# Will this change to a Trainium2 kernel pass its check?

The kernel runs 3 model parts in a row (gemma1b, dsv2, olmo1) on the 8 cores of one Trainium2 chip. It is written with Tile and Bass and kept as a source tree under src/, which a build step joins into one file. The check builds it, runs it in the instruction-level simulator with the race detector on, and compares the outputs with a reference. The source before the change passes.

## The change

~~~diff
--- a/src/common/setup.py
+++ b/src/common/setup.py
@@ -1,7 +1,7 @@
 import numpy as np
 from concourse import bass, mybir
 from src.common.arena import BF16, F32, WEIGHT, half
-from src.common.consts import ALU, EPS, FAR, GAINS, LATER, ROWS
+from src.common.consts import ALU, FAR, GAINS, LATER, LOG_EXP, ROWS
 from src.common import tables
 I32 = mybir.dt.int32
 AT = WEIGHT + 138496
@@ -24,6 +24,7 @@
     return t
 def load_first(nc, ins, c, t):
     nc.scalar.dma_start(c.ident32[:], t.tables[:, 0:128])
+    nc.scalar.preload_act_table_set(LOG_EXP)
     for name, (first, rows, _, _) in GAINS.items():
         if first < LATER:
             nc.scalar.dma_start(t.grow[first : first + rows, :], ins[name].rearrange("(r d) -> r d", d=128))
@@ -55,14 +56,9 @@
             dve.up(nc.vector.tensor_scalar(c.gain[:, at : at + count], got[:, at - first : at - first + count], added, factor, ALU.add, ALU.mult))
 def fill_first(nc, lanes, arena, c, t):
     b = arena.banks
-    uses = [c.eps, c.ident, c.ones, c.ident32, c.gain, c.cos1, c.sin1, c.cosq, c.sinq, t.grow, t.own, t.query, b[0], b[2]]
+    uses = [c.ident, c.gain, c.cos1, c.sin1, c.cosq, c.sinq, t.grow, t.own, t.query, b[0], b[2]]
     with lanes.section("setup", uses) as s:
         pe, act, dve = s.pe, s.act, s.dve
-        nc.vector.memset(c.ones[:], 1.0)
-        for i, value in enumerate(EPS):
-            nc.vector.memset(c.eps[:, i : i + 1], value)
-        ident = dve.up(nc.vector.tensor_copy(c.ident[:], c.ident32[:]))
-        nc.tensor.wait_ge(dve.sem, ident)
         rows = pe.up(nc.tensor.transpose(half(b[0])[:, 0:LATER], t.grow[:LATER, :], c.ident[:LATER, :LATER]))
         for i in range(2):
             last = nc.tensor.transpose(half(b[2])[:, 64 * i : 64 * i + 48], t.own[:48, i, :], c.ident[:48, :48])
--- a/src/common/softmax.py
+++ b/src/common/softmax.py
@@ -1,15 +1,20 @@
 from src.common.consts import ACT, ALU
 LOW = -3.0e38
-def rows(nc, s, bank, mask, masked, p, normed, st, ready, scale=1.0):
+def exps(nc, s, groups, scale=1.0):
     act, dve = s.act, s.dve
-    nc.vector.wait_ge(s.pe.sem, ready)
-    top = dve.up(nc.vector.tensor_tensor_reduce(masked, bank, mask, 1.0, LOW, ALU.add, ALU.max, st[:, 0:1]))
-    nc.vector.wait_ge(dve.sem, top)
-    top = dve.up(nc.vector.tensor_scalar(st[:, 1:2], st[:, 0:1], -scale, None, ALU.mult))
-    nc.scalar.wait_ge(dve.sem, top)
-    got = act.up(nc.scalar.activation(p, masked, ACT.Exp, bias=st[:, 1:2], scale=scale, accum_out=st[:, 2:3]))
-    nc.vector.wait_ge(act.sem, got)
-    inv = dve.up(nc.vector.reciprocal(st[:, 3:4], st[:, 2:3]))
-    nc.vector.wait_ge(dve.sem, inv)
-    return dve.up(nc.vector.tensor_scalar(normed, p, st[:, 3:4], None, ALU.mult))
+    tops = []
+    for bank, mask, masked, _, st, ready in groups:
+        nc.vector.wait_ge(s.pe.sem, ready)
+        top = dve.up(nc.vector.tensor_tensor_reduce(masked, bank, mask, 1.0, LOW, ALU.add, ALU.max, st[:, 0:1]))
+        nc.vector.wait_ge(dve.sem, top)
+        tops.append(dve.up(nc.vector.tensor_scalar(st[:, 1:2], st[:, 0:1], -scale, None, ALU.mult)))
+    counts = []
+    for (_, _, masked, p, st, _), top in zip(groups, tops):
+        nc.scalar.wait_ge(dve.sem, top)
+        counts.append(act.up(nc.scalar.activation(p, masked, ACT.Exp, bias=st[:, 1:2], scale=scale)))
+    return counts
+def sums(nc, ones, bank, weights, tiles):
+    for k in range(tiles):
+        last = nc.tensor.matmul(bank, ones[:, :], weights(k), start=k == 0, stop=k == tiles - 1)
+    return last
 
--- a/src/dsv2/mix.py
+++ b/src/dsv2/mix.py
@@ -1,16 +1,24 @@
-from src.common import ffn
+from src.common import ffn, softmax
+from src.common.consts import ALU
 from src.dsv2.config import TILES
 def run(env, m):
-    nc, lanes, c, b = env.nc, env.lanes, env.c, env.banks
-    with lanes.section("dsv2.mix", [m.v, m.pt, m.mix, m.wo, m.part, *b[:6]]) as s:
+    nc, c, b = env.nc, env.c, env.banks
+    with env.lanes.section("dsv2.mix", [m.v, m.pt, m.inv, m.mix, m.wo, m.part, c.ones, *b[:7]]) as s:
         pe, dve = s.pe, s.dve
-        ready = []
+        for h in range(2):
+            total = softmax.sums(nc, c.ones, b[6][:, 256 * h : 256 * h + 256], lambda k: m.pt[:, h, k, :], 2)
+        total = pe.up(total)
         for h in range(2):
             for k in range(2):
                 last = nc.tensor.matmul(b[h][:, :256], m.v[:, k, 128 * h : 128 * h + 128], m.pt[:, h, k, :], start=k == 0, stop=k == 1)
-            full = pe.up(last)
-            nc.vector.wait_ge(pe.sem, full)
-            ready.append(dve.up(nc.vector.tensor_copy(m.mix[:, h, :], b[h][:, :256])))
+            pe.up(last)
+        nc.vector.wait_ge(pe.sem, total)
+        inv = dve.up(nc.vector.reciprocal(m.inv[:].rearrange("p h q -> p (h q)"), b[6][:, :]))
+        nc.vector.wait_ge(dve.sem, inv)
+        ready = []
+        for h in range(2):
+            nc.vector.wait_ge(pe.sem, total + 1 + h)
+            ready.append(dve.up(nc.vector.tensor_tensor(m.mix[:, h, :], b[h][:, :256], m.inv[:, h, :], ALU.mult)))
         ffn.lower(
             nc, s, b[2:6], range(TILES), 2,
             lambda n, k: m.wo[:, k, 128 * n : 128 * n + 128],
--- a/src/dsv2/plan.py
+++ b/src/dsv2/plan.py
@@ -28,8 +28,8 @@
     "t": (A + 47008, [128, 2, 256], F32),
     "sm": (W + 146688, [128, 4, 256], F32),
     "st": (A + 53888, [128, 16], F32),
-    "p": (W + 138496, [128, 4, 256], F32),
-    "pn": (W + 142592, [128, 4, 256], BF16),
+    "p": (W + 138496, [128, 4, 256], BF16),
+    "inv": (W + 140544, [128, 2, 256], F32),
     "pt": (W + 144640, [128, 2, 2, 256], BF16),
     "part": (A + 37088, [128, 8, 16, 32], BF16),
     "sums": (A + 22848, [128, 8, 16, 32], BF16),
--- a/src/dsv2/scores.py
+++ b/src/dsv2/scores.py
@@ -2,21 +2,22 @@
 from src.common.arena import half
 def run(env, m):
     nc, lanes, c, b = env.nc, env.lanes, env.c, env.banks
-    with lanes.section("dsv2.scores", [m.q, m.kn, m.kr, m.sm, m.p, m.pn, m.pt, m.st, c.mask2, c.ident, *b[:6]]) as s:
+    with lanes.section("dsv2.scores", [m.q, m.kn, m.kr, m.sm, m.p, m.pt, m.st, c.mask2, c.ident, *b[:6]]) as s:
         pe, act, dve = s.pe, s.act, s.dve
-        full = []
+        groups = []
         for i in range(4):
             h, q = i // 2, slice(128 * (i % 2), 128 * (i % 2) + 128)
             nc.tensor.matmul(b[i][:, :256], m.q[:, h, q], m.kn[:, h, :], start=True, stop=False)
-            full.append(pe.up(nc.tensor.matmul(b[i][:, :256], m.q[:, 2, q], m.kr[:, h, :], start=False, stop=True)))
+            full = pe.up(nc.tensor.matmul(b[i][:, :256], m.q[:, 2, q], m.kr[:, h, :], start=False, stop=True))
+            groups.append((b[i][:, :256], c.mask2[:, i % 2, :], m.sm[:, i, :], m.p[:, i, :], m.st[:, 2 * i : 2 * i + 2], full))
+        counts = softmax.exps(nc, s, groups)
         for i in range(4):
             h, at = i // 2, 128 * (i % 2)
-            done = softmax.rows(nc, s, b[i][:, :256], c.mask2[:, i % 2, :], m.sm[:, i, :], m.p[:, i, :], m.pn[:, i, :], m.st[:, 4 * i : 4 * i + 4], full[i])
-            nc.tensor.wait_ge(dve.sem, done)
+            nc.tensor.wait_ge(act.sem, counts[i])
             for k in range(2):
-                last = nc.tensor.transpose(half(b[4 + h])[:, 256 * k + at : 256 * k + at + 128], m.pn[:, i, 128 * k : 128 * k + 128], c.ident[:, :])
+                last = nc.tensor.transpose(half(b[4 + h])[:, 256 * k + at : 256 * k + at + 128], m.p[:, i, 128 * k : 128 * k + 128], c.ident[:, :])
             flipped = pe.up(last)
             if i % 2:
-                nc.scalar.wait_ge(pe.sem, flipped)
-                act.up(nc.scalar.copy(m.pt[:, h, :, :].rearrange("p k q -> p (k q)"), half(b[4 + h])[:, :512]))
+                nc.vector.wait_ge(pe.sem, flipped)
+                dve.up(nc.vector.tensor_copy(m.pt[:, h, :, :].rearrange("p k q -> p (k q)"), half(b[4 + h])[:, :512]))
 
--- a/src/gemma1b/entry.py
+++ b/src/gemma1b/entry.py
@@ -1,32 +1,43 @@
 from concourse import bass
 from src.common import norms
 from src.common.arena import half
-from src.common.consts import ALU, gain
+from src.common.consts import ALU, EPS, gain
 from src.gemma1b.config import OWN, TILES, TURN
 def load(nc, ins, m, pid):
     nc.sync.dma_start(m.xo[:OWN, :], ins["gemma1b_x"].rearrange("(j c) d -> c j d", c=8)[bass.ds(pid, 1), :, :].rearrange("o j d -> (o j) d"))
-def run(env, m):
+def root(env, m):
     nc, lanes, c, b = env.nc, env.lanes, env.c, env.banks
-    with lanes.section("gemma.entry", [m.xo, m.xt, m.sq, m.xg, m.rs, m.hmine, c.ident, c.ones, c.gain, c.eps, b[6], b[7]]) as s:
+    with lanes.section("gemma.root", [m.xo, m.xt, m.sq, m.rs, c.ident, c.ident32, c.ones, c.eps, b[6], b[7]]) as s:
         pe, act, dve = s.pe, s.act, s.dve
+        nc.vector.memset(c.ones[:], 1.0)
+        for i, value in enumerate(EPS):
+            nc.vector.memset(c.eps[:, i : i + 1], value)
+        ident = dve.up(nc.vector.tensor_copy(c.ident[:], c.ident32[:]))
+        nc.tensor.wait_ge(dve.sem, ident)
         for k in range(TILES):
             last = nc.tensor.transpose(half(b[6])[:, 48 * k : 48 * k + 48], m.xo[:OWN, 128 * k : 128 * k + 128], c.ident[:OWN, :OWN])
         own = pe.up(last)
-        nc.vector.wait_ge(pe.sem, own)
-        xt = dve.up(nc.vector.tensor_copy(m.xt[:].rearrange("p n t -> p (n t)"), half(b[6])[:, 0:432]))
-        nc.scalar.wait_ge(dve.sem, xt)
-        sq = act.up(norms.squares(nc, m.sq[:], m.xt[:]))
-        nc.vector.wait_ge(dve.sem, xt)
-        xg = dve.up(nc.vector.tensor_tensor(m.xg[:], m.xt[:], norms.over_tokens(gain(c, "gemma1b_g_a"), OWN), ALU.mult))
+        flat = lambda t: t[:].rearrange("p n t -> p (n t)")
+        nc.scalar.wait_ge(pe.sem, own)
+        sq = act.up(norms.squares(nc, flat(m.sq), half(b[6])[:, 0:432]))
+        nc.vector.wait_ge(act.sem, sq)
+        dve.up(nc.vector.tensor_copy(flat(m.xt), half(b[6])[:, 0:432]))
         nc.tensor.wait_ge(act.sem, sq)
         total = pe.up(norms.total(nc, c.ones, b[7][:, :OWN], lambda k: m.sq[:, k, :], TILES))
-        root = norms.root(nc, s, m.rs[:], b[7][:, :OWN], c.eps[:, 0:1], (pe, total))
-        nc.vector.wait_ge(act.sem, root)
+        norms.root(nc, s, m.rs[:], b[7][:, :OWN], c.eps[:, 0:1], (pe, total))
+def run(env, m):
+    nc, lanes, c = env.nc, env.lanes, env.c
+    with lanes.section("gemma.entry", [m.xt, m.xg, m.rs, m.hmine, c.gain]) as s:
+        dve = s.dve
+        xg = dve.up(nc.vector.tensor_tensor(m.xg[:], m.xt[:], norms.over_tokens(gain(c, "gemma1b_g_a"), OWN), ALU.mult))
         nc.vector.wait_ge(dve.sem, xg)
         halves = lambda ap: ap.rearrange("p n (s t) -> p s n t", s=2)
         for i in range(2):
             got = dve.up(nc.vector.tensor_tensor(m.hmine[:, i, :, :], halves(m.xg[:])[:, i, :, :], norms.over_tiles(m.rs[:, TURN * i : TURN * i + TURN], TILES), ALU.mult))
         nc.vector.wait_ge(dve.sem, got)
-        copies = m.hmine[:, 0:2, :, :].rearrange("p s n t -> p (s n t)").unsqueeze(1).to_broadcast([128, 3, 432])
-        dve.up(nc.vector.tensor_copy(m.hmine[:, 2:8, :, :].rearrange("p (r s) n t -> p r (s n t)", r=3), copies))
+        nc.scalar.wait_ge(dve.sem, got)
+        pair = lambda ap: ap.rearrange("p s n t -> p (s n t)")
+        copies = pair(m.hmine[:, 0:2, :, :]).unsqueeze(1).to_broadcast([128, 2, 432])
+        dve.up(nc.vector.tensor_copy(m.hmine[:, 2:6, :, :].rearrange("p (r s) n t -> p r (s n t)", r=2), copies))
+        s.act.up(nc.scalar.copy(pair(m.hmine[:, 6:8, :, :]), pair(m.hmine[:, 0:2, :, :])))
 
--- a/src/gemma1b/mix.py
+++ b/src/gemma1b/mix.py
@@ -1,15 +1,20 @@
-from src.common import ffn
+from src.common import ffn, softmax
+from src.common.consts import ALU
 from src.gemma1b.config import QUERIES as Q, TILES
 def run(env, m):
     nc, b = env.nc, env.banks
-    with env.lanes.section("gemma.mix", [m.v, m.pt, m.mix, m.wo, m.yhead, b[0], b[1], b[3], *b[4:8]]) as s:
+    with env.lanes.section("gemma.mix", [m.v, m.pt, m.inv, m.mix, m.wo, m.yhead, env.c.ones, *b]) as s:
         ready = []
+        total = s.pe.up(softmax.sums(nc, env.c.ones, b[2][:, :Q], lambda i: m.pt[:, i, :], 3))
+        nc.vector.wait_ge(s.pe.sem, total)
+        inv = s.dve.up(nc.vector.reciprocal(m.inv[:], b[2][:, :Q]))
         for part in range(2):
             for i in range(3):
                 last = nc.tensor.matmul(b[part][:, :Q], m.v[:, i, 128 * part : 128 * part + 128], m.pt[:, i, :], start=i == 0, stop=i == 2)
             full = s.pe.up(last)
             nc.vector.wait_ge(s.pe.sem, full)
-            ready.append(s.dve.up(nc.vector.tensor_copy(m.mix[:, part, :], b[part][:, :Q])))
+            nc.vector.wait_ge(s.dve.sem, inv)
+            ready.append(s.dve.up(nc.vector.tensor_tensor(m.mix[:, part, :], b[part][:, :Q], m.inv[:], ALU.mult)))
         ffn.lower(
             nc, s, b[3:8], range(TILES), 2,
             lambda n, k: m.wo[:, k, 128 * n : 128 * n + 128],
--- a/src/gemma1b/plan.py
+++ b/src/gemma1b/plan.py
@@ -26,8 +26,8 @@
     "qrs": (A + 19008, [128, 192], F32),
     "qt": (A + 19776, [128, 2, 192], BF16),
     "sm": (A + 20544, [128, 2, 384], F32),
-    "p": (A + 23616, [128, 2, 384], F32),
-    "pn": (A + 26688, [128, 2, 384], BF16),
+    "p": (A + 23616, [128, 2, 384], BF16),
+    "inv": (A + 25152, [128, 192], F32),
     "pt": (A + 28224, [128, 3, 192], BF16),
     "st": (A + 29376, [128, 16], F32),
     "mix": (A + 29440, [128, 2, 192], BF16),
--- a/src/gemma1b/scores.py
+++ b/src/gemma1b/scores.py
@@ -4,21 +4,15 @@
 ROWS = 2 * OWN
 def run(env, m):
     nc, lanes, c, b = env.nc, env.lanes, env.c, env.banks
-    uses = [m.qt, m.kvall, m.vt, m.v, m.sm, m.p, m.pn, m.pt, m.st, c.mask1, c.ident, *b[:5]]
+    uses = [m.qt, m.kvall, m.vt, m.v, m.sm, m.p, m.pt, m.st, c.mask1, c.ident, *b[:5]]
     with lanes.section("gemma.scores", uses) as s:
         pe, act, dve = s.pe, s.act, s.dve
         ready = []
+        packed = dve.up(nc.vector.tensor_copy(m.vt[:].rearrange("p n (c t) -> p c n t", c=8), m.kvall[:, :, 2:4, :]))
         for g in range(2):
             for part in range(2):
                 last = nc.tensor.matmul(b[g][:ROWS, :384], m.qt[:, part, ROWS * g : ROWS * g + ROWS], m.kvall[:, :, part, :], start=part == 0, stop=part == 1)
-                if g + part == 0:
-                    env.stream.tick()
             ready.append(pe.up(last))
-        packed = dve.up(nc.vector.tensor_copy(m.vt[:].rearrange("p n (c t) -> p c n t", c=8), m.kvall[:, :, 2:4, :]))
-        done = []
-        for g in range(2):
-            st = m.st[:ROWS, 4 * g : 4 * g + 4]
-            done.append(softmax.rows(nc, s, b[g][:ROWS, :384], c.mask1[:ROWS, g, :], m.sm[:ROWS, g, :], m.p[:ROWS, g, :], m.pn[:ROWS, g, :], st, ready[g]))
         nc.tensor.wait_ge(dve.sem, packed)
         for i in range(3):
             for part in range(2):
@@ -26,16 +20,13 @@
         values = pe.up(last)
         nc.scalar.wait_ge(pe.sem, values)
         act.up(nc.scalar.copy(m.v[:].rearrange("p i e -> p (i e)"), half(b[4])[:, :768]))
+        groups = [(b[g][:ROWS, :384], c.mask1[:ROWS, g, :], m.sm[:ROWS, g, :], m.p[:ROWS, g, :], m.st[:ROWS, 2 * g : 2 * g + 2], ready[g]) for g in range(2)]
+        counts = softmax.exps(nc, s, groups)
         for g in range(2):
-            nc.tensor.wait_ge(dve.sem, done[g])
+            nc.tensor.wait_ge(act.sem, counts[g])
             for i in range(3):
-                last = nc.tensor.transpose(half(b[2 + g])[:, ROWS * i : ROWS * i + ROWS], m.pn[:ROWS, g, 128 * i : 128 * i + 128], c.ident[:ROWS, :ROWS])
+                last = nc.tensor.transpose(half(b[2 + g])[:, ROWS * i : ROWS * i + ROWS], m.p[:ROWS, g, 128 * i : 128 * i + 128], c.ident[:ROWS, :ROWS])
             flipped = pe.up(last)
-            dst, src = m.pt[:, :, ROWS * g : ROWS * g + ROWS], half(b[2 + g])[:, 0 : 3 * ROWS].rearrange("p (i q) -> p i q", i=3)
-            if g:
-                nc.vector.wait_ge(pe.sem, flipped)
-                dve.up(nc.vector.tensor_copy(dst, src))
-            else:
-                nc.scalar.wait_ge(pe.sem, flipped)
-                act.up(nc.scalar.copy(dst, src))
+            nc.vector.wait_ge(pe.sem, flipped)
+            dve.up(nc.vector.tensor_copy(m.pt[:, :, ROWS * g : ROWS * g + ROWS], half(b[2 + g])[:, 0 : 3 * ROWS].rearrange("p (i q) -> p i q", i=3)))
 
--- a/src/olmo1/config.py
+++ b/src/olmo1/config.py
@@ -3,6 +3,7 @@
 PAIRS = HEADS * SEQS
 SCALE = 0.088388348
 def cached(pair):
-    h, seq = divmod(pair, SEQS)
-    return seq * HEADS + h
+    h, col = divmod(pair, SEQS)
+    core, token = divmod(col, OWN)
+    return (8 * token + core) * HEADS + h
 
--- a/src/olmo1/mix.py
+++ b/src/olmo1/mix.py
@@ -1,14 +1,22 @@
 from src.common.consts import ALU
 from src.olmo1.config import PAIRS, cached
 def run(env, m):
-    nc, lanes, c, b = env.nc, env.lanes, env.c, env.banks
-    with lanes.section("olmo.mix", [m.v, m.pt, m.vt, m.t, m.mix, b[4], b[5]]) as s:
+    nc, b = env.nc, env.banks
+    with env.lanes.section("olmo.mix", [m.v, m.pt, m.vt, m.t, m.inv, m.mix, b[4], b[5]]) as s:
         pe, dve = s.pe, s.dve
         for pair in range(PAIRS):
             last = nc.tensor.matmul(b[5][:, pair : pair + 1], m.v[:, cached(pair), :], m.pt[:, pair : pair + 1], start=True, stop=True)
         full = pe.up(last)
-        t = dve.up(nc.vector.tensor_tensor(m.t[:], m.vt[:], b[4][:, :PAIRS], ALU.mult))
+        new, past = b[4][:, :PAIRS], b[4][:, 128 : 128 + PAIRS]
+        t = dve.up(nc.vector.tensor_copy(m.inv[:], new))
         nc.vector.wait_ge(dve.sem, t)
+        t = dve.up(nc.vector.tensor_tensor(m.inv[:], m.inv[:], past, ALU.add))
+        fresh = dve.up(nc.vector.tensor_tensor(m.t[:], m.vt[:], new, ALU.mult))
+        nc.vector.wait_ge(dve.sem, t)
+        inv = dve.up(nc.vector.reciprocal(m.inv[:], m.inv[:]))
         nc.vector.wait_ge(pe.sem, full)
-        dve.up(nc.vector.tensor_tensor(m.mix[:].rearrange("p h t -> p (h t)"), b[5][:, :PAIRS], m.t[:], ALU.add))
+        nc.vector.wait_ge(dve.sem, max(fresh, inv))
+        t = dve.up(nc.vector.tensor_tensor(m.t[:], m.t[:], b[5][:, :PAIRS], ALU.add))
+        nc.vector.wait_ge(dve.sem, t)
+        dve.up(nc.vector.tensor_tensor(m.mix[:].rearrange("p h t -> p (h t)"), m.t[:], m.inv[:], ALU.mult))
 
--- a/src/olmo1/output.py
+++ b/src/olmo1/output.py
@@ -4,7 +4,7 @@
 def residual(env, m):
     nc, c, b = env.nc, env.c, env.banks
     with env.lanes.section("olmo.residual", [m.res, m.resp, m.x, c.ident, b[4]]) as s:
-        packed = s.dve.up(nc.vector.tensor_copy(m.resp[:].rearrange("p n (t r) -> p r n t", r=8), m.res[:]))
+        packed = s.dve.up(nc.vector.tensor_copy(m.resp[:].rearrange("p n (r t) -> p r n t", r=8), m.res[:]))
         nc.tensor.wait_ge(s.dve.sem, packed)
         for n in range(2):
             last = nc.tensor.transpose(half(b[4])[:SEQS, 128 * n : 128 * n + 128], m.resp[:, n, :], c.ident[:, :])
@@ -23,5 +23,7 @@
 def buffer(env):
     return env.nc.dram_tensor("y2_all", [8, SEQS, 256], BF16)
 def store(env, every, out):
-    env.nc.sync.dma_start(out.rearrange("b (r n) -> r b n", r=8), every[:, :, :])
+    rows = out.rearrange("(j c) (r n) -> c j r n", c=8, r=8)
+    for c in range(8):
+        env.nc.sync.dma_start(rows[c], every[:, 6 * c : 6 * c + 6, :].rearrange("r j n -> j r n"))
 
--- a/src/olmo1/plan.py
+++ b/src/olmo1/plan.py
@@ -21,8 +21,8 @@
     "prod": (A + 16736, [128, 96], F32),
     "s": (A + 17120, [128, 96], F32),
     "st": (A + 17504, [128, 16], F32),
-    "p": (A + 17568, [128, 128], F32),
-    "pn": (A + 18080, [128, 128], BF16),
+    "p": (A + 17568, [128, 128], BF16),
+    "inv": (A + 17824, [128, 96], F32),
     "pt": (A + 18336, [128, 96], BF16),
     "new": (A + 18528, [128, 128], F32),
     "t": (A + 19040, [128, 96], F32),
--- a/src/olmo1/scores.py
+++ b/src/olmo1/scores.py
@@ -1,42 +1,39 @@
+from concourse import mybir
+from src.common.arena import half
 from src.common.consts import ACT, ALU
-from src.common.arena import half
 from src.olmo1.config import PAIRS, SCALE, cached
-from concourse import mybir
-def run(env, m):
-    nc, lanes, c, b = env.nc, env.lanes, env.c, env.banks
-    uses = [m.k, m.qr, m.s, m.st, m.p, m.pn, m.pt, m.new, c.ident, c.ident32, b[0], b[1], b[2], b[3], b[4]]
-    with lanes.section("olmo.scores", uses) as s:
-        pe, act, dve = s.pe, s.act, s.dve
+def products(env, m):
+    nc, c, b = env.nc, env.c, env.banks
+    with env.lanes.section("olmo.products", [m.k, m.qr, m.s, c.ident32, b[0], b[1]]) as s:
         for pair in range(PAIRS):
             last = nc.tensor.matmul(b[0][:, pair : pair + 1], m.k[:, cached(pair), :], m.qr[:, pair : pair + 1], start=True, stop=True)
-        full = pe.up(last)
-        nc.vector.wait_ge(pe.sem, full)
-        copied = dve.up(nc.vector.tensor_copy(m.s[:], b[0][:, :PAIRS]))
-        nc.tensor.wait_ge(dve.sem, copied)
-        rows = pe.up(nc.tensor.transpose(b[1][:PAIRS, :128], m.s[:, :], c.ident32[:, :]))
+        full = s.pe.up(last)
+        nc.vector.wait_ge(s.pe.sem, full)
+        copied = s.dve.up(nc.vector.tensor_copy(m.s[:], b[0][:, :PAIRS]))
+        nc.tensor.wait_ge(s.dve.sem, copied)
+        s.pe.up(nc.tensor.transpose(b[1][:PAIRS, :128], m.s[:, :], c.ident32[:, :]))
+def weights(env, m):
+    nc, b = env.nc, env.banks
+    with env.lanes.section("olmo.weights", [m.st, m.p, m.new, b[1], b[3]]) as s:
+        act, dve = s.act, s.dve
         st = lambda i: m.st[:PAIRS, i : i + 1]
-        nc.vector.wait_ge(pe.sem, rows)
         a = dve.up(nc.vector.reduce_max(st(0), b[1][:PAIRS, :128], axis=mybir.AxisListType.X))
         nc.vector.wait_ge(dve.sem, a)
         a = dve.up(nc.vector.tensor_tensor(st(1), st(0), b[3][:PAIRS, 0:1], ALU.max))
         nc.vector.wait_ge(dve.sem, a)
         a = dve.up(nc.vector.tensor_scalar(st(2), st(1), -SCALE, None, ALU.mult))
         nc.scalar.wait_ge(dve.sem, a)
-        act.up(nc.scalar.activation(m.p[:PAIRS, :], b[1][:PAIRS, :128], ACT.Exp, bias=st(2), scale=SCALE, accum_out=st(3)))
-        e = act.up(nc.scalar.activation(st(4), b[3][:PAIRS, 0:1], ACT.Exp, bias=st(2), scale=SCALE))
+        act.up(nc.scalar.activation(m.p[:PAIRS, :], b[1][:PAIRS, :128], ACT.Exp, bias=st(2), scale=SCALE))
+        e = act.up(nc.scalar.activation(st(3), b[3][:PAIRS, 0:1], ACT.Exp, bias=st(2), scale=SCALE))
         nc.vector.wait_ge(act.sem, e)
-        a = dve.up(nc.vector.tensor_tensor(st(5), st(3), st(4), ALU.add))
-        nc.vector.wait_ge(dve.sem, a)
-        a = dve.up(nc.vector.reciprocal(st(6), st(5)))
-        nc.vector.wait_ge(dve.sem, a)
-        a = dve.up(nc.vector.tensor_scalar(m.pn[:PAIRS, :], m.p[:PAIRS, :], st(6), None, ALU.mult))
-        nc.tensor.wait_ge(dve.sem, a)
-        flipped = pe.up(nc.tensor.transpose(half(b[2])[:, :PAIRS], m.pn[:PAIRS, :], c.ident[:PAIRS, :PAIRS]))
-        nc.scalar.wait_ge(pe.sem, flipped)
-        act.up(nc.scalar.copy(m.pt[:], half(b[2])[:, :PAIRS]))
-        a = dve.up(nc.vector.tensor_tensor(st(7), st(4), st(6), ALU.mult))
-        nc.vector.wait_ge(dve.sem, a)
-        a = dve.up(nc.vector.tensor_copy(m.new[:PAIRS, :], st(7).to_broadcast([PAIRS, 128])))
-        nc.tensor.wait_ge(dve.sem, a)
-        pe.up(nc.tensor.matmul(b[4][:, :PAIRS], m.new[:PAIRS, :], c.ident32[:PAIRS, :PAIRS], start=True, stop=True))
+        dve.up(nc.vector.tensor_copy(m.new[:PAIRS, :], st(3).to_broadcast([PAIRS, 128])))
+def flip(env, m):
+    nc, c, b = env.nc, env.c, env.banks
+    with env.lanes.section("olmo.flip", [m.p, m.pt, m.new, c.ident, c.ident32, c.ones, b[2], b[4]]) as s:
+        flipped = s.pe.up(nc.tensor.transpose(half(b[2])[:, :PAIRS], m.p[:PAIRS, :], c.ident[:PAIRS, :PAIRS]))
+        nc.vector.wait_ge(s.pe.sem, flipped)
+        copied = s.dve.up(nc.vector.tensor_copy(m.pt[:], half(b[2])[:, :PAIRS]))
+        nc.tensor.matmul(b[4][:, :PAIRS], m.new[:PAIRS, :], c.ident32[:PAIRS, :PAIRS], start=True, stop=True)
+        nc.tensor.wait_ge(s.dve.sem, copied)
+        s.pe.up(nc.tensor.matmul(b[4][:, 128 : 128 + PAIRS], c.ones[:, :], m.pt[:, :], start=True, stop=True))
 
--- a/src/olmo1/token.py
+++ b/src/olmo1/token.py
@@ -10,7 +10,7 @@
             for h in range(HEADS):
                 at = PAIRS * (i % 2) + SEQS * h
                 for k in range(TILES):
-                    last = nc.tensor.matmul(bank[:, at : at + SEQS], w[:, k, 128 * h : 128 * h + 128], m.hall[:, :, k, :].rearrange("p c t -> p t c"), start=k == 0, stop=k == TILES - 1)
+                    last = nc.tensor.matmul(bank[:, at : at + SEQS], w[:, k, 128 * h : 128 * h + 128], m.hall[:, :, k, :], start=k == 0, stop=k == TILES - 1)
             if i:
                 full = pe.up(last)
             if i == 1:
--- a/src/schedule.py
+++ b/src/schedule.py
@@ -43,13 +43,12 @@
     with tc.manual_schedule():
         gemma_attention(env, g, d, t)
         gemma_ffn(env, g, d)
-        dsv2_attention(env, d, g)
+        dsv2_attention(env, d, g, o)
         dsv2_out(env, d, g, o)
         d_ffn.first(env, d)
         env.stream.gate()
         more = o_layer.loads(env, o)
-        env.stream.batch(*more["k1"])
-        env.stream.batch(*more["qkv"])
+        env.stream.batch(*more["qkv"][1:])
         tail(env, g, d, o, outs, more)
 def gemma_attention(env, g, d, t):
     nc, tc, stream = env.nc, env.tc, env.stream
@@ -57,9 +56,10 @@
     pid = nc.sync.partition_id()
     g_entry.load(nc, env.ins, g, pid)
     setup.load_own(nc, env.ins, env.c, t, pid)
-    stream.run(g_layer.attention_loads(env, g))
-    nc.scalar.preload_act_table_set(LOG_EXP)
+    *first, wo = g_layer.attention_loads(env, g)
+    stream.run(first)
     with Round(tc, [g.hq[:], g.kvall[:], g.ysums[:], g.hall[:]]) as r:
+        g_entry.root(env, g)
         setup.fill_first(nc, env.lanes, env.arena, env.c, t)
         g_entry.run(env, g)
         r.scatter(0, g.hmine[:])
@@ -69,6 +69,7 @@
         setup.mask(nc, env.lanes, env.c, t)
         g_queries.run(env, g)
         stream.gate()
+        stream.batch(*wo)
         stream.run(g_layer.lift_loads(env, g))
         g_scores.run(env, g)
         g_mix.run(env, g)
@@ -88,32 +89,34 @@
     stream.batch(*more["w_kv"])
     stream.batch(*more["w_q"])
     d_ffn.prepare(env, d)
-    stream.batch(d_layer.lift_loads(env, d)[0])
+    stream.batch(*d_layer.lift_loads(env, d)[:2])
     g_ffn.lower(env, g)
-def dsv2_attention(env, d, g):
+def dsv2_attention(env, d, g, o):
     nc, tc, stream = env.nc, env.tc, env.stream
     more = d_layer.lift_loads(env, d)
     with Round(tc, [g.sumsa[:], d.hall[:], d.latall[:]]) as r:
         r.scatter(0, g.parta[:])
         d_layer.pack(env, d)
         nc.scalar.preload_act_table_set(GELU)
-        g_ffn.lift_piece(env, g, 0, 6)
+        g_ffn.lift_piece(env, g, 0, 3)
         nc.scalar.preload_act_table_set(LOG_EXP)
         g_fold.run(env, g, second=False)
         stream.gate()
-        stream.batch(*more[1:3])
+        stream.batch(*more[2:4])
         d_entry.run(env, d)
         r.gather(1, d.h[:])
         d_latent.run(env, d)
         r.gather(2, d.lat[:])
         nc.scalar.preload_act_table_set(GELU)
-        g_ffn.lift_piece(env, g, 6, 7)
+        g_ffn.lift_piece(env, g, 3, 7)
         nc.scalar.preload_act_table_set(LOG_EXP)
         d_queries.run(env, d)
         stream.gate()
-        stream.batch(*more[3:])
+        stream.batch(*more[4:])
         d_ffn.prepare_lower(env, d)
         stream.batch(*d_layer.lower_loads(env, d))
+        stream.batch(*o_layer.loads(env, o)["k0"])
+        stream.batch(*o_layer.loads(env, o)["k1"])
         d_keys.run(env, d)
     d_scores.run(env, d)
     d_mix.run(env, d)
@@ -122,11 +125,12 @@
         r.scatter(0, d.part[:])
         g_ffn.lower_piece(env, g, 0, 9)
         r.scatter(2, g.partb[:])
+        o_cache.run(env, o, 0, 16)
         d_attn_out.run(env, d)
         env.stream.gate()
-        env.stream.batch(*o_layer.loads(env, o)["k0"])
+        env.stream.batch(*o_layer.loads(env, o)["qkv"][:1])
         r.gather(1, d.h[:])
-        o_cache.run(env, o, 0, 24)
+        o_cache.run(env, o, 16, 56)
         g_fold.run(env, g, second=True)
 def tail(env, g, d, o, outs, more):
     nc, tc, stream = env.nc, env.tc, env.stream
@@ -138,7 +142,6 @@
         nc.scalar.preload_act_table_set(LOG_EXP)
         d_fold.run(env, d, second=False)
         stream.gate()
-        stream.batch(*more["qkv"][1:])
         stream.batch(*more["v"])
         stream.batch(*more["wo"])
         o_entry.run(env, o, d.y1t)
@@ -151,11 +154,13 @@
         d_ffn.lift_piece(env, d, 2, 6)
         nc.scalar.preload_act_table_set(LOG_EXP)
         o_token.run(env, o)
-        o_cache.run(env, o, 24, 96)
+        o_cache.run(env, o, 56, 96)
         o_output.residual(env, o)
         d_ffn.lower_piece(env, d, 0, 16)
         r.scatter(3, d.partb[:])
-        o_scores.run(env, o)
+        o_scores.products(env, o)
+        o_scores.weights(env, o)
+        o_scores.flip(env, o)
         o_mix.run(env, o)
         r.gather(2, o.mix[:])
         d_fold.run(env, d, second=True)
~~~

## Review

The change moves setup writes, drops normalisation before transposes, shifts tile placements in three plans and reorders DMA batches. Which files does src/ hold, so that placement, sections and the stream can be located?

~~~text
$ wc -l src/*
    1 src/NAME
  206 src/build.py
   22 src/common/arena.py
   38 src/common/consts.py
   11 src/common/env.py
   39 src/common/exchange.py
   46 src/common/ffn.py
   32 src/common/heads.py
   17 src/common/leave.py
   17 src/common/norms.py
   37 src/common/order.py
  115 src/common/setup.py
   14 src/common/softmax.py
   28 src/common/stream.py
   19 src/common/tables.py
   25 src/dsv2/attn_out.py
    7 src/dsv2/config.py
   18 src/dsv2/entry.py
   41 src/dsv2/ffn.py
   13 src/dsv2/fold.py
   33 src/dsv2/keys.py
   25 src/dsv2/latent.py
   18 src/dsv2/layer.py
   19 src/dsv2/mix.py
   11 src/dsv2/output.py
   47 src/dsv2/plan.py
   26 src/dsv2/queries.py
   21 src/dsv2/scores.py
   41 src/gemma1b/attn_out.py
    8 src/gemma1b/config.py
   31 src/gemma1b/entry.py
   38 src/gemma1b/ffn.py
   26 src/gemma1b/fold.py
   25 src/gemma1b/keys.py
   13 src/gemma1b/layer.py
   18 src/gemma1b/mix.py
   11 src/gemma1b/output.py
   50 src/gemma1b/plan.py
   21 src/gemma1b/queries.py
   40 src/gemma1b/scores.py
   17 src/main.py
   22 src/olmo1/cache.py
    7 src/olmo1/config.py
   24 src/olmo1/entry.py
   10 src/olmo1/layer.py
   13 src/olmo1/mix.py
   26 src/olmo1/output.py
   35 src/olmo1/plan.py
   41 src/olmo1/scores.py
   31 src/olmo1/token.py
  166 src/schedule.py
 1660 total
~~~

The listing shows that src/ has 51 files, 1660 lines, with src/common/order.py, stream.py, arena.py and src/schedule.py present. This read asks how a section orders its tiles against other sections and engines.

~~~text
$ cat -n src/common/order.py | sed -n '1,37p'
1	ENGINES = ("pe", "act", "dve", "pool")
2	class Line:
3	    def __init__(self, sem):
4	        self.sem, self.n = sem, 0
5	    def up(self, ins):
6	        ins.then_inc(self.sem, 1)
7	        self.n += 1
8	        return self.n
9	class Section:
10	    def __init__(self, tc, name, sems, uses):
11	        self.tc, self.name, self.uses, self.done = tc, name, list(uses), {}
12	        self.lines = {e: Line(sems[e]) for e in ENGINES}
13	        self.early = set()
14	    def __enter__(self):
15	        self.pe, self.act, self.dve, self.pool = (self.lines[e] for e in ENGINES)
16	        self.ctx = self.tc.tile_critical(name=self.name, done=self.done)
17	        self.ctx.__enter__()
18	        return self
19	    def free(self, line, count, *tensors):
20	        self.done.setdefault((line.sem, count), []).extend(t[:] for t in tensors)
21	        self.early |= {id(t) for t in tensors}
22	    def __exit__(self, *exc):
23	        if exc[0] is None:
24	            last = [t[:] for t in self.uses if id(t) not in self.early]
25	            for line in self.lines.values():
26	                if line.n:
27	                    self.done.setdefault((line.sem, line.n), []).extend(last)
28	        return self.ctx.__exit__(*exc)
29	class Lanes:
30	    RING = 4
31	    def __init__(self, tc):
32	        self.tc, self.turn = tc, 0
33	        self.sets = [{e: tc.alloc_semaphore(f"lane_{e}{i}") for e in ENGINES} for i in range(self.RING)]
34	    def section(self, name, uses):
35	        sems = self.sets[self.turn % self.RING]
36	        self.turn += 1
37	        return Section(self.tc, name, sems, uses)
~~~

The listing showed src/schedule.py with 166 lines. This read asks for the second half of the order: dsv2 attention, dsv2 output and the tail with the olmo sections.

~~~text
$ cat -n src/schedule.py | sed -n '81,160p'
81	        setup.fill_rest(nc, env.lanes, env.arena, env.c, t)
82	def gemma_ffn(env, g, d):
83	    stream = env.stream
84	    g_ffn.lift(env, g)
85	    stream.gate()
86	    stream.run(g_layer.lower_loads(env, g))
87	    more = d_layer.attention_loads(env, d)
88	    stream.batch(*more["w_kv"])
89	    stream.batch(*more["w_q"])
90	    d_ffn.prepare(env, d)
91	    stream.batch(d_layer.lift_loads(env, d)[0])
92	    g_ffn.lower(env, g)
93	def dsv2_attention(env, d, g):
94	    nc, tc, stream = env.nc, env.tc, env.stream
95	    more = d_layer.lift_loads(env, d)
96	    with Round(tc, [g.sumsa[:], d.hall[:], d.latall[:]]) as r:
97	        r.scatter(0, g.parta[:])
98	        d_layer.pack(env, d)
99	        nc.scalar.preload_act_table_set(GELU)
100	        g_ffn.lift_piece(env, g, 0, 6)
101	        nc.scalar.preload_act_table_set(LOG_EXP)
102	        g_fold.run(env, g, second=False)
103	        stream.gate()
104	        stream.batch(*more[1:3])
105	        d_entry.run(env, d)
106	        r.gather(1, d.h[:])
107	        d_latent.run(env, d)
108	        r.gather(2, d.lat[:])
109	        nc.scalar.preload_act_table_set(GELU)
110	        g_ffn.lift_piece(env, g, 6, 7)
111	        nc.scalar.preload_act_table_set(LOG_EXP)
112	        d_queries.run(env, d)
113	        stream.gate()
114	        stream.batch(*more[3:])
115	        d_ffn.prepare_lower(env, d)
116	        stream.batch(*d_layer.lower_loads(env, d))
117	        d_keys.run(env, d)
118	    d_scores.run(env, d)
119	    d_mix.run(env, d)
120	def dsv2_out(env, d, g, o):
121	    with Round(env.tc, [d.sums[:], d.hall2[:], g.sumsb[:]]) as r:
122	        r.scatter(0, d.part[:])
123	        g_ffn.lower_piece(env, g, 0, 9)
124	        r.scatter(2, g.partb[:])
125	        d_attn_out.run(env, d)
126	        env.stream.gate()
127	        env.stream.batch(*o_layer.loads(env, o)["k0"])
128	        r.gather(1, d.h[:])
129	        o_cache.run(env, o, 0, 24)
130	        g_fold.run(env, g, second=True)
131	def tail(env, g, d, o, outs, more):
132	    nc, tc, stream = env.nc, env.tc, env.stream
133	    y0, y1, y2 = g_output.buffer(env), d_output.buffer(env), o_output.buffer(env)
134	    with Round(tc, [d.sumsa[:], o.hall[:], o.mixall[:], d.sumsb[:], o.res[:], y0[:], y1[:], y2[:]]) as r:
135	        r.scatter(0, d.parta[:])
136	        nc.scalar.preload_act_table_set(SILU)
137	        d_ffn.lift_piece(env, d, 0, 2)
138	        nc.scalar.preload_act_table_set(LOG_EXP)
139	        d_fold.run(env, d, second=False)
140	        stream.gate()
141	        stream.batch(*more["qkv"][1:])
142	        stream.batch(*more["v"])
143	        stream.batch(*more["wo"])
144	        o_entry.run(env, o, d.y1t)
145	        r.gather(1, o.h[:])
146	        r.scatter(4, d.y1t[:, :, 0:6].rearrange("p (s n) t -> p s n t", s=8))
147	        g_output.rows(env, g)
148	        r.to_rank0(5, g.nat[:48, :])
149	        on_rank0(tc, lambda: g_output.store(env, y0, outs[0]))
150	        nc.scalar.preload_act_table_set(SILU)
151	        d_ffn.lift_piece(env, d, 2, 6)
152	        nc.scalar.preload_act_table_set(LOG_EXP)
153	        o_token.run(env, o)
154	        o_cache.run(env, o, 24, 96)
155	        o_output.residual(env, o)
156	        d_ffn.lower_piece(env, d, 0, 16)
157	        r.scatter(3, d.partb[:])
158	        o_scores.run(env, o)
159	        o_mix.run(env, o)
160	        r.gather(2, o.mix[:])
~~~

The listing showed src/dsv2/plan.py with 47 lines. This read asks at which offsets the dsv2 tiles lie, because the new inv tile is placed at W + 140544.

~~~text
$ cat -n src/dsv2/plan.py | sed -n '1,47p'
1	from src.common.arena import BF16, F32, WEIGHT as W, WORK as A
2	TABLE = {
3	    "wkv": (W + 69312, [128, 16, 576], BF16),
4	    "wq": (W + 87744, [128, 16, 384], BF16),
5	    "wqr": (W + 100032, [128, 16, 128], BF16),
6	    "lift": (W + 104128, [128, 4, 512], BF16),
7	    "wo": (W + 108224, [128, 2, 2048], BF16),
8	    "gate": (W + 116416, [128, 11040], BF16),
9	    "up": (W, [128, 11040], BF16),
10	    "down": (W + 22080, [128, 6, 2048], BF16),
11	    "wkr": (A + 25152, [128, 16, 128], BF16),
12	    "hall": (W + 138496, [128, 8, 16, 32], BF16),
13	    "xg": (A + 13280, [128, 16, 32], F32),
14	    "sq": (A + 15328, [128, 16, 32], BF16),
15	    "lv": (A + 13280, [128, 4, 256], BF16),
16	    "h": (A + 16352, [128, 16, 32], BF16),
17	    "rs": (A + 17376, [128, 32], F32),
18	    "lat": (A + 17504, [128, 5, 32], BF16),
19	    "latg": (A + 17824, [128, 4, 32], F32),
20	    "lsq": (A + 18336, [128, 4, 32], BF16),
21	    "lrs": (A + 18592, [128, 32], F32),
22	    "mix": (A + 18720, [128, 2, 256], BF16),
23	    "latall": (A + 29920, [128, 8, 5, 32], BF16),
24	    "q": (A + 32480, [128, 3, 256], BF16),
25	    "kn": (A + 34016, [128, 2, 256], BF16),
26	    "kr": (A + 35040, [128, 2, 256], BF16),
27	    "v": (A + 36064, [128, 2, 256], BF16),
28	    "t": (A + 47008, [128, 2, 256], F32),
29	    "sm": (W + 146688, [128, 4, 256], F32),
30	    "st": (A + 53888, [128, 16], F32),
31	    "p": (W + 138496, [128, 4, 256], F32),
32	    "pn": (W + 142592, [128, 4, 256], BF16),
33	    "pt": (W + 144640, [128, 2, 2, 256], BF16),
34	    "part": (A + 37088, [128, 8, 16, 32], BF16),
35	    "sums": (A + 22848, [128, 8, 16, 32], BF16),
36	    "x1": (A + 32480, [128, 16, 32], F32),
37	    "hall2": (A + 3328, [128, 8, 16, 32], BF16),
38	    "act": (A + 34560, [128, 3, 208], F32),
39	    "hida": (A + 19744, [128, 6, 48], BF16),
40	    "hidb": (A, [128, 6, 208], BF16),
41	    "parta": (A + 23232, [128, 8, 16, 6], BF16),
42	    "sumsa": (A + 24768, [128, 8, 16, 6], BF16),
43	    "partb": (A + 37920, [128, 8, 16, 26], BF16),
44	    "sumsb": (A + 44576, [128, 8, 16, 26], BF16),
45	    "y1t": (A + 51232, [128, 16, 32], BF16),
46	    "nat": (A + 37088, [128, 2048], BF16),
47	}
~~~

The listing showed src/olmo1/plan.py with 35 lines. This read asks where the olmo k tiles, qkv weights and scores tiles lie, since the loads of k and wq are moved earlier and the scores tiles change.

~~~text
$ cat -n src/olmo1/plan.py | sed -n '1,35p'
1	from src.common.arena import BF16, F32, WEIGHT as W, WORK as A
2	TABLE = {
3	    "k": (W + 71232, [128, 96, 128], BF16),
4	    "v": (W + 46656, [128, 96, 128], BF16),
5	    "wq": (W + 95808, [128, 16, 256], BF16),
6	    "wk": (W + 104000, [128, 16, 256], BF16),
7	    "wv": (W + 138496, [128, 16, 256], BF16),
8	    "wo0": (W + 112192, [128, 8, 256], BF16),
9	    "wo1": (W + 146688, [128, 8, 256], BF16),
10	    "mean": (A + 11520, [128, 6], F32),
11	    "cen": (A + 11552, [128, 16, 6], F32),
12	    "cg": (A + 11936, [128, 16, 6], F32),
13	    "sq": (A + 12320, [128, 16, 6], BF16),
14	    "rs": (A + 12512, [128, 8], F32),
15	    "h": (A + 12544, [128, 16, 6], BF16),
16	    "hall": (A + 13280, [128, 8, 16, 6], BF16),
17	    "qk": (A + 14816, [128, 192], BF16),
18	    "turned": (A + 15200, [128, 192], F32),
19	    "qr": (A + 15968, [128, 192], BF16),
20	    "vt": (A + 16352, [128, 96], F32),
21	    "prod": (A + 16736, [128, 96], F32),
22	    "s": (A + 17120, [128, 96], F32),
23	    "st": (A + 17504, [128, 16], F32),
24	    "p": (A + 17568, [128, 128], F32),
25	    "pn": (A + 18080, [128, 128], BF16),
26	    "pt": (A + 18336, [128, 96], BF16),
27	    "new": (A + 18528, [128, 128], F32),
28	    "t": (A + 19040, [128, 96], F32),
29	    "mix": (A + 19424, [128, 2, 48], BF16),
30	    "mixall": (A + 52256, [128, 8, 2, 48], BF16),
31	    "res": (A + 30400, [128, 8, 2, 6], BF16),
32	    "resp": (A + 30592, [128, 2, 48], BF16),
33	    "x": (A + 30784, [128, 256], BF16),
34	    "y": (A + 31296, [128, 256], BF16),
35	}
~~~

The plans gave the offsets: olmo k spans W + 71232 to W + 95808, over dsv2 wkv and wq. Hazards: k loads before the last reader of wkv or wq, qkv first load over dsv2 wq or wqr, inv over live tiles, semaphore ring reuse, column order. The diff slices the qkv loads and moves the k0 and k1 loads. This read of src/olmo1/layer.py asks which tiles each entry of loads fills and in which pieces.

~~~text
$ cat -n src/olmo1/layer.py | sed -n '1,10p'
1	def loads(env, m):
2	    rows = lambda name: env.ins["olmo1_" + name].rearrange("(k p) n -> p k n", p=128)
3	    cache = lambda name: env.ins["olmo1_" + name].rearrange("b h s e -> s (b h) e")
4	    k, wo = cache("k_past"), rows("w_o")
5	    return {
6	        "k0": [(m.k, k[:, :48, :], m.k[:, :48, :])], "k1": [(m.k, k[:, 48:, :], m.k[:, 48:, :])],
7	        "qkv": [(m.wq, rows("w_q")), (m.wk, rows("w_k")), (m.wv, rows("w_v"))],
8	        "v": [(m.v, cache("v_past"))],
9	        "wo": [(m.wo0, wo[:, 0:8, :]), (m.wo1, wo[:, 8:16, :])],
10	    }
~~~

The diff makes the column order of olmo core-major in token.py. This read of src/olmo1/token.py asks what in that file depends on the order of columns.

~~~text
$ cat -n src/olmo1/token.py | sed -n '1,31p'
1	from src.common.consts import ALU
2	from src.olmo1.config import HEADS, PAIRS, SEQS, TILES
3	def run(env, m):
4	    nc, lanes, c, b = env.nc, env.lanes, env.c, env.banks
5	    uses = [m.hall, m.wq, m.wk, m.wv, m.qk, m.turned, m.qr, m.vt, m.prod, c.turn64, c.gain, c.ones32, *b[:4]]
6	    with lanes.section("olmo.token", uses) as s:
7	        pe, act, dve = s.pe, s.act, s.dve
8	        for i, w in enumerate((m.wq, m.wk, m.wv)):
9	            bank = b[0] if i < 2 else b[1]
10	            for h in range(HEADS):
11	                at = PAIRS * (i % 2) + SEQS * h
12	                for k in range(TILES):
13	                    last = nc.tensor.matmul(bank[:, at : at + SEQS], w[:, k, 128 * h : 128 * h + 128], m.hall[:, :, k, :].rearrange("p c t -> p t c"), start=k == 0, stop=k == TILES - 1)
14	            if i:
15	                full = pe.up(last)
16	            if i == 1:
17	                nc.scalar.wait_ge(pe.sem, full)
18	                qk = act.up(nc.scalar.copy(m.qk[:], b[0][:, : 2 * PAIRS]))
19	        nc.tensor.wait_ge(act.sem, qk)
20	        swapped = pe.up(nc.tensor.matmul(b[2][:, : 2 * PAIRS], c.turn64[:, :], m.qk[:, :], start=True, stop=True))
21	        nc.scalar.wait_ge(pe.sem, full)
22	        act.up(nc.scalar.copy(m.vt[:], b[1][:, :PAIRS]))
23	        nc.vector.wait_ge(pe.sem, swapped)
24	        t = dve.up(nc.vector.tensor_scalar(m.turned[:], b[2][:, : 2 * PAIRS], c.gain[:, 93:94], None, ALU.mult))
25	        nc.vector.wait_ge(act.sem, qk)
26	        nc.vector.wait_ge(dve.sem, t)
27	        t = dve.up(nc.vector.scalar_tensor_tensor(m.qr[:], b[0][:, : 2 * PAIRS], c.gain[:, 92:93], m.turned[:], ALU.mult, ALU.add))
28	        nc.vector.wait_ge(dve.sem, t)
29	        t = dve.up(nc.vector.tensor_tensor(m.prod[:], m.qr[:, :PAIRS], m.qr[:, PAIRS:], ALU.mult))
30	        nc.tensor.wait_ge(dve.sem, t)
31	        pe.up(nc.tensor.matmul(b[3][:PAIRS, 0:1], m.prod[:, :], c.ones32[:, :], start=True, stop=True))
~~~

The loads go through m.k as one tile with two batches and no reader between them now, and wkr starts at A + 25152 like the new gemma inv. Which src/dsv2 lines read wkv, wq, wqr, hall and lift?

~~~text
$ grep -rnE 'm\.(wkv|wq|wqr|wkr|lift|hall|wo|latall)\b' src/dsv2
src/dsv2/latent.py:6:    uses = [m.h, m.wkv, m.wkr, m.lat, m.latg, m.lsq, m.lrs, c.ones, c.gain, c.eps, b[5], b[6]]
src/dsv2/latent.py:11:                w = m.wkv[:, k, 128 * n : 128 * n + 128] if n < L else m.wkr[:, k, :]
src/dsv2/mix.py:5:    with lanes.section("dsv2.mix", [m.v, m.pt, m.mix, m.wo, m.part, *b[:6]]) as s:
src/dsv2/mix.py:16:            lambda n, k: m.wo[:, k, 128 * n : 128 * n + 128],
src/dsv2/queries.py:5:    with lanes.section("dsv2.queries", [m.hall, m.wq, m.wqr, m.q, m.t, c.turn32, c.cos2, c.sin2, *b[:4]]) as s:
src/dsv2/queries.py:10:                w = m.wqr[:, k, :] if n == 2 else m.wq[:, k, 192 * n : 192 * n + 128]
src/dsv2/queries.py:11:                last = nc.tensor.matmul(b[n][:, :256], w, m.hall[:, :, k, :], start=k == 0, stop=k == TILES - 1)
src/dsv2/layer.py:5:    return {name: [(w, rows(env, name))] for w, name in ((m.wkv, "w_kv"), (m.wq, "w_q"), (m.lift, "w_lift"), (m.wo, "w_o"))}
src/dsv2/layer.py:8:    with env.lanes.section("dsv2.pack", [m.wq, m.wkv, m.wqr, m.wkr]) as s:
src/dsv2/layer.py:9:        kv = m.wkv[:, :, 512:576].unsqueeze(2).to_broadcast([128, 16, 2, 64])
src/dsv2/layer.py:10:        s.pool.up(nc.gpsimd.tensor_copy(m.wkr[:].rearrange("p k (r e) -> p k r e", r=2), kv))
src/dsv2/layer.py:11:        q = m.wq[:].rearrange("p k (h e) -> p k h e", h=2)[:, :, :, 128:192]
src/dsv2/layer.py:12:        s.pool.up(nc.gpsimd.tensor_copy(m.wqr[:].rearrange("p k (h e) -> p k h e", h=2), q))
src/dsv2/keys.py:5:    with lanes.section("dsv2.keys", [m.latall, m.lv, m.lift, m.kn, m.kr, m.v, m.t, c.turn32, c.cos2, c.sin2, *b[3:8]]) as s:
src/dsv2/keys.py:8:        packed = dve.up(nc.vector.tensor_copy(m.lv[:].rearrange("p k (c j) -> p c k j", c=8), m.latall[:, :, :L, :]))
src/dsv2/keys.py:9:        raw = m.latall[:, :, L, :]
src/dsv2/keys.py:13:                last = nc.tensor.matmul(b[4 + h][:, :256], m.lift[:, k, 256 * h : 256 * h + 128], m.latall[:, :, k, :], start=k == 0, stop=k == L - 1)
src/dsv2/keys.py:20:                w = m.lift[:, k, :].rearrange("p (h e) -> p h e", h=2)[:, :, 128:256]
~~~

The grep showed wkv read in latent.py and layer.py, wq in queries.py and layer.py. The section code relies on done as a promise about tiles. Which page of docs/ explains tile_critical and done?

~~~text
$ grep -rnE 'tile_critical|done=|overlap' docs
(library or docs, not printed)
~~~

The resp and store lines change to a core-major row order. This read of src/olmo1/output.py asks which rows residual, project and store use.

~~~text
$ cat -n src/olmo1/output.py | sed -n '1,26p'
1	from src.common.arena import BF16, half
2	from src.common.consts import ALU
3	from src.olmo1.config import SEQS
4	def residual(env, m):
5	    nc, c, b = env.nc, env.c, env.banks
6	    with env.lanes.section("olmo.residual", [m.res, m.resp, m.x, c.ident, b[4]]) as s:
7	        packed = s.dve.up(nc.vector.tensor_copy(m.resp[:].rearrange("p n (t r) -> p r n t", r=8), m.res[:]))
8	        nc.tensor.wait_ge(s.dve.sem, packed)
9	        for n in range(2):
10	            last = nc.tensor.transpose(half(b[4])[:SEQS, 128 * n : 128 * n + 128], m.resp[:, n, :], c.ident[:, :])
11	        full = s.pe.up(last)
12	        nc.vector.wait_ge(s.pe.sem, full)
13	        s.dve.up(nc.vector.tensor_copy(m.x[:SEQS, :], half(b[4])[:SEQS, :256]))
14	def project(env, m):
15	    nc, lanes, b = env.nc, env.lanes, env.banks
16	    with lanes.section("olmo.project", [m.mixall, m.wo0, m.wo1, m.x, m.y, b[6]]) as s:
17	        for r in range(8):
18	            for h in range(2):
19	                last = nc.tensor.matmul(b[6][:SEQS, :256], m.mixall[:, r, h, :], (m.wo0, m.wo1)[r // 4][:, 2 * (r % 4) + h, :], start=r + h == 0, stop=r + h == 8)
20	        full = s.pe.up(last)
21	        nc.vector.wait_ge(s.pe.sem, full)
22	        s.dve.up(nc.vector.tensor_tensor(m.y[:SEQS, :], b[6][:SEQS, :256], m.x[:SEQS, :], ALU.add))
23	def buffer(env):
24	    return env.nc.dram_tensor("y2_all", [8, SEQS, 256], BF16)
25	def store(env, every, out):
26	    env.nc.sync.dma_start(out.rearrange("b (r n) -> r b n", r=8), every[:, :, :])
~~~

The grep of docs/ listed the section text under programming-models/02-tile.md, likely below docs/trainium-docs. This read asks what orders sections, aliasing tiles and reused semaphores.

~~~text
$ cat -n docs/trainium-docs/programming-models/02-tile.md | sed -n '132,180p'
(library or docs, not printed)
~~~

The section page says that two tensors which alloc_sbuf_tensor_at placed on shared bytes under different names are aliases for Tile, and that it orders accesses to them at the edges of a section with done=. This read of src/common/arena.py asks whether the placements pass through that aliasing under different names.

~~~text
$ cat -n src/common/arena.py | sed -n '1,22p'
1	from types import SimpleNamespace
2	from concourse import mybir
3	BF16, F32 = mybir.dt.bfloat16, mybir.dt.float32
4	CONST, WORK, WEIGHT, END = 0, 7936, 62016, 212800
5	class Arena:
6	    def __init__(self, nc, stack):
7	        self.nc = nc
8	        self.base = -(-nc.sbuf_base // 64) * 64
9	        self.slab = stack.enter_context(nc.sbuf_tensor("arena", [128, END // 4], F32, align_bytes=64))
10	        assert nc.sbuf_base - self.base >= END, (nc.sbuf_base, self.base)
11	        self.banks = [stack.enter_context(nc.psum_tensor(f"bank{i}", [128, 512], F32)) for i in range(8)]
12	    def lay(self, prefix, table):
13	        out = {}
14	        for name, (at, shape, dtype) in table.items():
15	            size = 2 if dtype == BF16 else 4
16	            for n in shape[1:]:
17	                size *= n
18	            assert at % 32 == 0 and at + size <= END, (prefix, name, at, size)
19	            out[name] = self.nc.alloc_sbuf_tensor_at(f"{prefix}_{name}", shape, dtype, offset=self.base + at)
20	        return SimpleNamespace(**out)
21	def half(bank):
22	    return bank[:, :].bitcast(BF16)
~~~

arena.py line 19 places each tile of a plan with alloc_sbuf_tensor_at under its own name, so plan tiles on shared bytes are aliases by the section page.

## Verdict

1. The change defers softmax normalisation, moves part of the setup into gemma.root, loads olmo k earlier and makes olmo columns core-major.
2. Memory: gemma inv starts at A + 23616 + 1536 = A + 25152, dsv2 inv at W + 138496 + 2048 = W + 140544, olmo inv at A + 17568 + 256 = A + 17824; each ends before its pt. arena.py line 19 gives separate names, so by the section page Tile orders accesses to aliases such as gemma inv and dsv2 wkr at the edges of sections.
3. Early k0 and k1 overlay wkv and wq. Their readers, layer.py lines 9 and 11, latent.py line 11 and queries.py line 10, are issued earlier; keys.py reads lift. By the section page the loads are ordered behind these readers at the edges of the sections.
4. Ring reuse: by the section page the values in done= count from each section's entry, so the split sections can share the ring's semaphores.
5. Waits: gemma.root waits for ident after the memsets.
6. Columns, the heaviest risk: hall is c, t; cached gives batch 8 * token + core; resp packs r, t; store writes rows j, c. They agree.
7. Open, weighed small: d_attn_out's banks and limits on eight stores. The outcome is likely a pass.

Forecast: passes.

## The check

~~~text
tile_stack_gemma1b_dsv2_olmo1.py: 49 modules, 1534 lines
Relative error of output 0 in the simulator: 4.996e-03
Relative error of output 1 in the simulator: 6.588e-03
Relative error of output 2 in the simulator: 7.414e-03
1 passed
~~~

## What the pass rests on

The check answered that the changed kernel passes, with relative errors of 4.996e-03, 6.588e-03 and 7.414e-03. The weightiest order is likely that the k1 load stands behind d_queries, which reads wq on shared bytes. How often do those schedule lines occur, and in which order?

~~~text
$ grep -rnE 'd_queries\.run|\["k[01]"\]|d_latent\.run|d_layer\.pack|d_keys\.run' src/schedule.py
99:        d_layer.pack(env, d)
108:        d_latent.run(env, d)
113:        d_queries.run(env, d)
118:        stream.batch(*o_layer.loads(env, o)["k0"])
119:        stream.batch(*o_layer.loads(env, o)["k1"])
120:        d_keys.run(env, d)
~~~

The bytes of k and wq were computed from the plans, and queries.py line 10 was seen only as one match. This read of src/dsv2/queries.py asks which columns and rows of wq the section reads, and whether any other copy is used.

~~~text
$ cat -n src/dsv2/queries.py | sed -n '1,26p'
1	from src.common.consts import ACT, ALU
2	from src.dsv2.config import SCALE, TILES
3	def run(env, m):
4	    nc, lanes, c, b = env.nc, env.lanes, env.c, env.banks
5	    with lanes.section("dsv2.queries", [m.hall, m.wq, m.wqr, m.q, m.t, c.turn32, c.cos2, c.sin2, *b[:4]]) as s:
6	        pe, act, dve = s.pe, s.act, s.dve
7	        full = {}
8	        for n in (2, 0, 1):
9	            for k in range(TILES):
10	                w = m.wqr[:, k, :] if n == 2 else m.wq[:, k, 192 * n : 192 * n + 128]
11	                last = nc.tensor.matmul(b[n][:, :256], w, m.hall[:, :, k, :], start=k == 0, stop=k == TILES - 1)
12	                if n == 2 and k == 0:
13	                    env.stream.tick()
14	            full[n] = pe.up(last)
15	        for n in (2, 0, 1):
16	            nc.scalar.wait_ge(pe.sem, full[n])
17	            got = act.up(nc.scalar.activation(m.q[:, n, :], b[n][:, :256], ACT.Copy, scale=SCALE))
18	            if n == 2:
19	                nc.tensor.wait_ge(act.sem, got)
20	                swapped = pe.up(nc.tensor.matmul(b[3][:, :256], c.turn32[:, :], m.q[:, 2, :], start=True, stop=True))
21	                nc.vector.wait_ge(act.sem, got)
22	                dve.up(nc.vector.tensor_tensor(m.t[:, 0, :], m.q[:, 2, :], c.cos2[:], ALU.mult))
23	                nc.vector.wait_ge(pe.sem, swapped)
24	                t = dve.up(nc.vector.tensor_tensor(m.t[:, 1, :], b[3][:, :256], c.sin2[:], ALU.mult))
25	                nc.vector.wait_ge(dve.sem, t)
26	                dve.up(nc.vector.tensor_tensor(m.q[:, 2, :], m.t[:, 0, :], m.t[:, 1, :], ALU.add))
~~~

The lines answered that d_queries.run at line 113 stands ahead of k0 and k1 at lines 118 and 119, each printed once, and that queries.py line 10 reads m.wq itself. Does the check fail once the k1 load stands ahead of d_queries?

In src/schedule.py the k1 load is issued behind d_queries.run. Rows 48 to 95 of olmo k fill W + 71232 + 48 * 256 = W + 83520 to W + 95808, and dsv2 wq lies from W + 87744 to W + 100032. By the section page Tile orders accesses to these aliases at the edges of the sections, so the load, issued later, waits for the queries. Issued ahead of them, it puts k into bytes of wq, and queries.py line 11 multiplies by them. The kernel should fail with a bad read: wq bytes last written through olmo k.

~~~diff
--- a/src/schedule.py
+++ b/src/schedule.py
@@ -110,13 +110,13 @@
         nc.scalar.preload_act_table_set(GELU)
         g_ffn.lift_piece(env, g, 3, 7)
         nc.scalar.preload_act_table_set(LOG_EXP)
+        stream.batch(*o_layer.loads(env, o)["k1"])
         d_queries.run(env, d)
         stream.gate()
         stream.batch(*more[4:])
         d_ffn.prepare_lower(env, d)
         stream.batch(*d_layer.lower_loads(env, d))
         stream.batch(*o_layer.loads(env, o)["k0"])
-        stream.batch(*o_layer.loads(env, o)["k1"])
         d_keys.run(env, d)
     d_scores.run(env, d)
     d_mix.run(env, d)
~~~

Bad read: the simulator should stop at the matmul in src/dsv2/queries.py line 11, reading m.wq, with a message that the bytes are uninitialized or potentially conflicting with the olmo k tile.

~~~text
tile_stack_gemma1b_dsv2_olmo1.py: 49 modules, 1534 lines
E   concourse.bass_interp.WorkerFailure: Worker process crashed during simulation: 6 (exit code 1)
E   Worker 6 raised RuntimeError: Attempt to read data for sbuf tensor timed_kernel/dsv2_wq_160 (id: 73) accessed memory that's potentially conflicting with
E     - timed_kernel/olmo_k_203 (debug: Some(OpDebugInfo(OpDebugInfoData { op_name: None, tensorizer_id: None, filename: Some("tile_stack_gemma1b_dsv2_olmo1.py"), lineno: Some(22), bass_funcname: Some("common_arena__Arena.lay"), kernel_name: Some("test_tile_stack_gemma1b_dsv2_olmo1:timed_kernel"), 
E    [len(self.mem_ids) = 157]
E   caused by RuntimeError: in instruction I-1391: OpDebugInfo(OpDebugInfoData { op_name: None, tensorizer_id: None, filename: Some("tile_stack_gemma1b_dsv2_olmo1.py"), lineno: Some(574), bass_funcname: Some("dsv2_queries__run"), kernel_name: Some("test_tile_stack_gemma1b_dsv2_olmo1:timed_kernel"), 
1 failed
~~~

## Why

In src/schedule.py the changed kernel issues the k1 load at line 119, behind d_queries.run at line 113. k1 fills rows 48 to 95 of olmo k, W + 83520 up to W + 95808, and dsv2 wq starts at W + 87744, so the two share bytes; src/dsv2/queries.py line 10 takes weights from wq for n = 0 and 1. That kernel passed. With only the k1 load moved ahead of d_queries.run, worker 6 raised an error in dsv2_queries__run: a read of dsv2_wq potentially conflicting with olmo_k. The runs do not isolate the inv tiles, the column order or the deferred normalisation. In these runs the kernel passed with the k1 load issued behind d_queries.run, as in the source before the change, and failed with it ahead.

Read before the verdict: src/common/order.py:1-37, src/schedule.py:81-160, src/dsv2/plan.py:1-47, src/olmo1/plan.py:1-35, src/olmo1/layer.py:1-10, src/olmo1/token.py:1-31, src/olmo1/output.py:1-26, docs/trainium-docs/programming-models/02-tile.md:132-180, src/common/arena.py:1-22.
